# Will this change to a Trainium2 kernel pass its check?

The kernel runs 3 model parts in a row (vith, stable3, phimoe) on the 8 cores of one Trainium2 chip. It is written with Tile and Bass and kept as a source tree under src/, which a build step joins into one file. The check builds it, runs it in the instruction-level simulator with the race detector on, and compares the outputs with a reference. The source before the change passes.

## The change

~~~diff
--- a/src/common/sections.py
+++ b/src/common/sections.py
@@ -4,12 +4,12 @@
         "qkT P w_o w_up w_down own b_o b_down xo got mix mT h2 h2T x1 all2 h2r hid0 hid1 part0 part1 part2 inbox y0 n1 nT row3 "
         "bcol rows4 angles raw3 w3 tmp3 alln hn w_o3 gates gates_f chosen chosen_b count route pick pick_g back gates_all "
         "chosen_all w_gate0 w_gate1 w_gate1b w_upm cs sn P3a0 P3a1 P3b0 P3b1 part3 qkT3 qk3 v3 mix3 inbox3 mT3 rot turn "
-        "w_dn_b backs0 backs1 "
+        "w_dn_b backs "
     ).split(),
     "second": (
         "eye low lowT sel colf eps st mv rcp y0 row3 rows4 w3 hn w_o3 pick w_gate0 w_gate1 w_gate1b w_upm cs sn P3a0 P3a1 "
-        "P3b0 P3b1 part3 y1 qkT3 qk3 v3 mix3 inbox3 mT3 rot turn w_dn_b w_dn_a h hall y1b hid_rows sg hid4 hxT yx backs0 "
-        "backs1 res inbox4 y2 "
+        "P3b0 P3b1 part3 y1 qkT3 qk3 v3 mix3 inbox3 mT3 rot turn w_dn_b w_dn_a h hall y1b hid_rows sg hid4 hxT yx backs "
+        "res inbox4 y2 "
     ).split(),
 }
 def tiles(k, name):
--- a/src/phimoe/finish.py
+++ b/src/phimoe/finish.py
@@ -12,12 +12,12 @@
     s, T, pe, dve = k.s, k.t, k.pe, k.dve
     out = k.pd[d % 2][:, 0, :256]
     if i == 0:
-        pe.wait_ge(s.r_b, 2 * GAIN)
+        pe.wait_ge(s.r_b, GAIN)
         pe.wait_ge(s.r_m, GAIN)
         dve.wait_ge(s.r_res, GAIN)
     pe.wait_ge(s.d_free, max(d - 1, 0))
     for r in range(8):
-        op = pe.matmul(out, (T.backs0, T.backs1)[i][:, r, :], T.inbox4[:, r, :], start=r == 0, stop=r == 7)
+        op = pe.matmul(out, T.backs[:, r, i * 128 : i * 128 + 128], T.inbox4[:, r, :], start=r == 0, stop=r == 7)
     op.then_inc(s.d_full, 1)
     dve.wait_ge(s.d_full, d + 1)
     dve.tensor_tensor(T.y2[:, i], out, T.res[:, i], OP.add).then_inc(s.d_free, 1)
--- a/src/phimoe/plan.py
+++ b/src/phimoe/plan.py
@@ -25,9 +25,8 @@
     "sg": (48128, (128, 448), F32, 8, 8),
     "hid4": (29696, (128, 4, 128), BF, 8, 8),
     "hxT": (25600, (128, 16, 128), BF, 8, 8),
-    "yx": (53504, (128, 2048), BF, 8, 9),
-    "backs0": (50944, (128, 8, 128), BF, 6, 9),
-    "backs1": (162816, (128, 8, 128), BF, 6, 9),
+    "yx": (16384, (128, 2048), BF, 8, 9),
+    "backs": (50944, (128, 8, 256), BF, 6, 9),
     "inbox4": (200576, (128, 8, 256), BF, 8, 9),
     "res": (198528, (128, 2, 256), BF, 7, 9),
     "y2": (199552, (128, 2, 256), BF, 8, 9),
--- a/src/phimoe/route.py
+++ b/src/phimoe/route.py
@@ -50,9 +50,7 @@
     dve.tensor_copy(T.back[:], flipped(k.pd[d % 2])).then_inc(s.d_free, 1)
     return d + 1
 def send(k):
-    T = k.t
-    for i, backs in enumerate((T.backs0, T.backs1)):
-        push(k, backs[:], T.back[:, i * 128 : i * 128 + 128], k.s.r_b, k.s.t_y, repeat="R p n -> S p R n")
+    push(k, k.t.backs[:], k.t.back[:], k.s.r_b, k.s.t_y, repeat="R p n -> S p R n")
 def flipped(slot):
     return slot[:, 0, :128].bitcast(BF)
 def flip_back(k, slot):
--- a/src/schedule.py
+++ b/src/schedule.py
@@ -8,7 +8,7 @@
 def settle(k):
     s, pool = k.s, k.pool
     vith_sends = (s.t_mix, 2), (s.t_h2, 3), (s.t_n, 2), (s.t_p0, 2), (s.t_p1, 2), (s.t_p2, 2)
-    other_sends = (s.t_q0, 4), (s.t_q1, 4), (s.t_h, 1), (s.t_m, 1), (s.t_y, 9), (s.t_cr, 3), (s.hello, 1)
+    other_sends = (s.t_q0, 4), (s.t_q1, 4), (s.t_h, 1), (s.t_m, 1), (s.t_y, 8), (s.t_cr, 3), (s.hello, 1)
     for sem, n in vith_sends + other_sends:
         pool.wait_ge(sem, SENT * n)
 def store(k, out, src):
--- a/src/stable3/plan.py
+++ b/src/stable3/plan.py
@@ -11,7 +11,7 @@
     "alln": (190336, (128, 2, 8, 10, 32), BF, 4, 6),
     "hn": (200576, (128, 10, 512), BF, 4, 7),
     "w_o3": (16384, (128, 3, 2560), BF, 5, 7),
-    "P3a0": (53504, (128, 2, 384), BF, 5, 7),
+    "P3a0": (162816, (128, 2, 384), BF, 5, 7),
     "P3a1": (55040, (128, 2, 384), BF, 5, 7),
     "P3b0": (56576, (128, 2, 512), BF, 5, 7),
     "P3b1": (186496, (128, 2, 512), BF, 6, 7),
--- a/src/vith/plan.py
+++ b/src/vith/plan.py
@@ -14,7 +14,7 @@
     "P": (16384, (128, 2, 6, 768), BF, 1, 1),
     "w_o": (75776, (128, 10, 1280), BF, 0, 2),
     "w_up": (139776, (128, 10, 640), BF, 0, 4),
-    "w_down": (152576, (128, 5, 1280), BF, 0, 5),
+    "w_down": (152576, (128, 5, 1280), BF, 0, 4),
     "own": (165376, (96, 1280), BF, 0, 2),
     "b_o": (205696, (96, 1280), BF, 0, 2),
     "b_down": (208256, (96, 1280), BF, 0, 3),
@@ -27,7 +27,7 @@
     "x1": (178816, (96, 1280), F32, 2, 6),
     "all2": (16384, (128, 3, 8, 10, 2, 16), BF, 2, 4),
     "h2r": (183936, (128, 2, 1280), BF, 2, 3),
-    "hid0": (50944, (128, 5, 256), BF, 3, 5),
+    "hid0": (50944, (128, 5, 256), BF, 3, 4),
     "hid1": (53504, (128, 5, 256), BF, 3, 4),
     "part0": (56064, (128, 1280), BF, 3, 4),
     "part1": (58624, (128, 1280), BF, 3, 6),
~~~

## Review

The diff merges backs0 and backs1 into one tile, moves yx to 16384 and P3a0 to 162816, and shortens w_down and hid0 by one phase. Which files does src/ hold, so that the plans and the code of each phase can be opened?

~~~text
$ wc -l src/*
    1 src/NAME
  206 src/build.py
   28 src/common/arena.py
   51 src/common/consts.py
   12 src/common/exchange.py
    7 src/common/flip.py
   19 src/common/fold.py
   12 src/common/kernel.py
   21 src/common/norm.py
   21 src/common/sections.py
   21 src/common/sems.py
   38 src/common/softmax.py
   11 src/common/stream.py
    6 src/common/types.py
   12 src/common/warm.py
   13 src/main.py
    5 src/phimoe/config.py
  112 src/phimoe/experts.py
   28 src/phimoe/finish.py
   49 src/phimoe/further.py
   54 src/phimoe/load.py
   14 src/phimoe/norm.py
   24 src/phimoe/order.py
   44 src/phimoe/plan.py
   62 src/phimoe/route.py
   50 src/schedule.py
   39 src/stable3/attend.py
    1 src/stable3/config.py
   27 src/stable3/finish.py
   21 src/stable3/load.py
  106 src/stable3/order.py
   45 src/stable3/out_proj.py
   32 src/stable3/plan.py
   75 src/stable3/qkv.py
   35 src/stable3/weights.py
   35 src/vith/attend.py
    3 src/vith/config.py
   27 src/vith/embed.py
   40 src/vith/finish.py
   50 src/vith/load.py
   59 src/vith/mlp.py
   75 src/vith/norm2.py
  192 src/vith/order.py
   47 src/vith/out_proj.py
   43 src/vith/plan.py
   40 src/vith/prep.py
   32 src/vith/qkv.py
 1945 total
~~~

The listing gave 1945 lines, with plans under vith, stable3 and phimoe and one arena file under common. How does src/common/arena.py turn an offset into memory, and what does it do with two phase numbers?

~~~text
$ cat -n src/common/arena.py | sed -n '1,28p'
1	from concourse import mybir
2	from src.common.consts import TENSORS as CONSTS
3	from src.phimoe.plan import TENSORS as PHIMOE
4	from src.stable3.plan import TENSORS as STABLE3
5	from src.vith.plan import TENSORS as VITH
6	BASE, END = 16640, 229344
7	TABLE = {**CONSTS, **VITH, **STABLE3, **PHIMOE}
8	def size(shape, dtype):
9	    n = mybir.dt.size(dtype)
10	    for d in shape[1:]:
11	        n *= d
12	    return n
13	def check_plan():
14	    rows = [(o, o + size(sh, dt), a, b, n) for n, (o, sh, dt, a, b) in TABLE.items()]
15	    for i, (lo, hi, a, b, n) in enumerate(rows):
16	        assert lo % 32 == 0 and BASE + hi <= END, (n, lo, hi)
17	        for lo2, hi2, a2, b2, m in rows[:i]:
18	            assert hi <= lo2 or hi2 <= lo or b < a2 or b2 < a, f"{n} {lo}-{hi} phases {a}-{b} and {m} {lo2}-{hi2} phases {a2}-{b2}"
19	def place(k):
20	    check_plan()
21	    nc = k.nc
22	    k.close.enter_context(nc.sbuf_tensor("arena", [128, END - BASE], mybir.dt.uint8))
23	    k.t = type("Tensors", (), {})()
24	    for name, (offset, shape, dtype, _, _) in TABLE.items():
25	        setattr(k.t, name, nc.alloc_sbuf_tensor_at(name, list(shape), dtype, offset=BASE + offset))
26	    k.pa, k.pd = ([nc.alloc_psum_tensor(f"{r}{i}", [128, 2, 512], mybir.dt.float32) for i in range(2)] for r in ("pa", "pd"))
27	def deep(k, a):
28	    return (k.pa[0], k.pd[0], k.pa[1], k.pd[1])[a % 4], max(a - 3, 0)
~~~

The listing named src/schedule.py at 50 lines. In which order does it run the sections, and what does settle wait for?

~~~text
$ cat -n src/schedule.py | sed -n '1,50p'
1	from src.common.exchange import PAIR_GAIN, SENT
2	from src.common.sections import finished, marked
3	from src.common.types import BF
4	from src.phimoe import further
5	from src.phimoe import order as phimoe
6	from src.stable3 import order as stable3
7	from src.vith import order as vith
8	def settle(k):
9	    s, pool = k.s, k.pool
10	    vith_sends = (s.t_mix, 2), (s.t_h2, 3), (s.t_n, 2), (s.t_p0, 2), (s.t_p1, 2), (s.t_p2, 2)
11	    other_sends = (s.t_q0, 4), (s.t_q1, 4), (s.t_h, 1), (s.t_m, 1), (s.t_y, 9), (s.t_cr, 3), (s.hello, 1)
12	    for sem, n in vith_sends + other_sends:
13	        pool.wait_ge(sem, SENT * n)
14	def store(k, out, src):
15	    k.nc.sync.dma_start(out=out, in_=src, cond=k.pid == 0)
16	def store_rows(k, out, rows, c):
17	    store(k, *(x.rearrange("(a b c) n -> b a (c n)", b=16, c=c) for x in (out, rows[:, :])))
18	def run(k):
19	    tc, nc, s, outs = k.tc, k.nc, k.s, k.outs
20	    y0 = nc.dram_tensor("y0_all", [768, 1280], BF, addr_space="Shared")
21	    y1 = [nc.dram_tensor(f"y1_{g}", [256, 2560], BF, addr_space="Shared") for g in range(2)]
22	    y2 = [nc.dram_tensor(f"y2_{i}", [128, 2048], BF, addr_space="Shared") for i in range(2)]
23	    done = {(s.r_y00, PAIR_GAIN): [y0[:, :]], (s.r_y01, PAIR_GAIN): [y0[:, :]]}
24	    with tc.tile_critical(name="first", done=done):
25	        a, d = vith.front(k)
26	        a, d = vith.attention(k, a, d)
27	        a, d = vith.owner(k, a, d)
28	        a, d = vith.mlp_groups(k, a, d)
29	        a, d = stable3.first(k, a, d, y0)
30	        done |= marked(k, "first")
31	    store_rows(k, outs[0], y0, 4)
32	    tc.no_sync_barrier()
33	    done = {(s.r_y10, PAIR_GAIN): [y1[0][:, :]], (s.r_y11, PAIR_GAIN): [y1[1][:, :]]}
34	    done |= {(s.r_y20, PAIR_GAIN): [y2[0][:, :]], (s.r_y21, PAIR_GAIN): [y2[1][:, :]]}
35	    with tc.tile_critical(name="second", done=done):
36	        a, d = stable3.second(k, a, d, y1[0])
37	        k.sp.wait_ge(s.t_q1, 4 * SENT)
38	        a, d = phimoe.first_pass(k, a, d, y1[1])
39	        a, d = phimoe.output(k, a, d, y2)
40	        settle(k)
41	        done |= finished(k, "second", a, d)
42	    for g in range(2):
43	        store_rows(k, outs[1][256 * g : 256 * g + 256, :], y1[g], 2)
44	    for i in range(2):
45	        store_rows(k, outs[2][128 * i : 128 * i + 128, :], y2[i], 2)
46	    (count,) = nc.values_load_multi_w_load_instructions(
47	        k.t.count[0:1, 0:1], min_val=0, max_val=256, skip_runtime_bounds_check_because="a count of 256 tokens", bass_reorder=False
48	    )[1]
49	    further.passes(k, count, y2, outs[2])
50	    k.close.close()
~~~

The listing named src/stable3/plan.py at 32 lines. Which tiles of this plan share bytes with the moved P3a0, the merged backs or the moved yx?

~~~text
$ cat -n src/stable3/plan.py | sed -n '1,32p'
1	from src.common.types import BF, F32
2	TENSORS = {
3	    "row3": (9856, (128, 2, 480), BF, 2, 7),
4	    "bcol": (11776, (128, 20, 32), BF, 0, 2),
5	    "cs": (15616, (128, 4, 20), BF, 0, 7),
6	    "sn": (15776, (128, 4, 20), BF, 0, 7),
7	    "angles": (15936, (128, 2, 4, 10), BF, 0, 7),
8	    "raw3": (101376, (128, 3, 2, 10, 320), BF, 0, 3),
9	    "w3": (31744, (128, 10, 3, 320), BF, 2, 7),
10	    "tmp3": (195456, (128, 2, 960), F32, 2, 3),
11	    "alln": (190336, (128, 2, 8, 10, 32), BF, 4, 6),
12	    "hn": (200576, (128, 10, 512), BF, 4, 7),
13	    "w_o3": (16384, (128, 3, 2560), BF, 5, 7),
14	    "P3a0": (53504, (128, 2, 384), BF, 5, 7),
15	    "P3a1": (55040, (128, 2, 384), BF, 5, 7),
16	    "P3b0": (56576, (128, 2, 512), BF, 5, 7),
17	    "P3b1": (186496, (128, 2, 512), BF, 6, 7),
18	    "qkT3": (133120, (128, 8, 512), BF, 5, 7),
19	    "qk3": (141312, (128, 4, 8, 128), BF, 5, 7),
20	    "v3": (149504, (128, 4, 4, 81), BF, 5, 7),
21	    "part3": (152576, (128, 2, 2560), BF, 6, 7),
22	    "y1": (178816, (96, 2560), BF, 7, 9),
23	    "y1b": (20480, (96, 2560), BF, 8, 9),
24	    "mix3": (4768, (128, 4, 384), BF, 4, 7),
25	    "inbox3": (165376, (128, 2, 2560), BF, 5, 9),
26	    "mT3": (175616, (128, 2, 3, 128), BF, 5, 7),
27	    "rot": (210816, (128, 2, 8, 20), F32, 5, 7),
28	    "turn": (2848, (128, 2, 8, 20), F32, 5, 7),
29	}
30	SMALL = ["g_s", "b_s", "cos", "sin"]
31	EARLY = ["q0", "q1", "k0", "k1", "v0", "v1"]
32	LATE = ["w_o30", "w_o31", "w_o32"]
~~~

The arena asserts that offsets are multiples of 32, that tiles end within END, and that two tiles with common bytes have disjoint phases; backs 50944-55040, P3a0 162816-164352 and yx 16384-20480 satisfy it. Open hazards: backs over hid0, hid1; yx over w_o3; P3a0 over w_down; the counts of r_b and t_y. Where are these named?

~~~text
$ grep -rnE 'backs|r_b\b|t_y\b|hid0|hid1|w_down|P3a|\byx\b|T\.w_o3|\.back\b|d_yx|g_yx|r_yx' src
src/main.py:10:    spec |= {"vith_w_down": rows, "stable3_w_o": rows}
src/stable3/plan.py:14:    "P3a0": (53504, (128, 2, 384), BF, 5, 7),
src/stable3/plan.py:15:    "P3a1": (55040, (128, 2, 384), BF, 5, 7),
src/stable3/finish.py:23:    push(k, dst, k.t.y1[32:64, :], k.s.r_y10, k.s.t_y, repeat="R (i p) n -> S i R p n", sizes={"i": 2})
src/stable3/finish.py:27:    push(k, dst, k.t.y1b[64:96, :], k.s.r_y11, k.s.t_y, repeat="R (i p) n -> S i R p n", sizes={"i": 2})
src/stable3/out_proj.py:28:            op = pe.matmul(ps[:, u, :320], T.mT3[:, i % 2, j, :], T.w_o3[:, j, lo : lo + 320], start=j == 0, stop=j == 2)
src/stable3/attend.py:9:    return ((T.P3a0, T.P3a1), (T.P3b0, T.P3b1))[i % 2][b]
src/schedule.py:11:    other_sends = (s.t_q0, 4), (s.t_q1, 4), (s.t_h, 1), (s.t_m, 1), (s.t_y, 9), (s.t_cr, 3), (s.hello, 1)
src/common/sections.py:4:        "qkT P w_o w_up w_down own b_o b_down xo got mix mT h2 h2T x1 all2 h2r hid0 hid1 part0 part1 part2 inbox y0 n1 nT row3 "
src/common/sections.py:6:        "chosen_all w_gate0 w_gate1 w_gate1b w_upm cs sn P3a0 P3a1 P3b0 P3b1 part3 qkT3 qk3 v3 mix3 inbox3 mT3 rot turn "
src/common/sections.py:7:        "w_dn_b backs0 backs1 "
src/common/sections.py:10:        "eye low lowT sel colf eps st mv rcp y0 row3 rows4 w3 hn w_o3 pick w_gate0 w_gate1 w_gate1b w_upm cs sn P3a0 P3a1 "
src/common/sections.py:11:        "P3b0 P3b1 part3 y1 qkT3 qk3 v3 mix3 inbox3 mT3 rot turn w_dn_b w_dn_a h hall y1b hid_rows sg hid4 hxT yx backs0 "
src/common/sections.py:12:        "backs1 res inbox4 y2 "
src/common/sems.py:16:    "r_n1", "r_n2", "r_h", "r_b", "r_res",
src/common/sems.py:18:    "t_mix", "t_h2", "t_n", "t_h", "t_y", "t_cr",
src/vith/mlp.py:8:    return (k.t.hid0, k.t.hid1)[g % 2]
src/vith/mlp.py:32:    pe.wait_ge(s.ld[N["w_down"] % 16], 16 * (N["w_down"] // 16 + 1))
src/vith/mlp.py:44:                op = pe.matmul(ps[:, h, :320], hidden(k, g)[:, f, i * 128 : i * 128 + 128], T.w_down[:, f, lo : lo + 320], start=f == 0, stop=f == HID - 1)
src/vith/plan.py:17:    "w_down": (152576, (128, 5, 1280), BF, 0, 5),
src/vith/plan.py:30:    "hid0": (50944, (128, 5, 256), BF, 3, 5),
src/vith/plan.py:31:    "hid1": (53504, (128, 5, 256), BF, 3, 4),
src/vith/plan.py:43:THIRD = ["w_up", "w_down"]
src/vith/finish.py:21:    push(k, dst, src, (k.s.r_y00, k.s.r_y01)[u > 0], k.s.t_y, repeat="R (i p) n -> S i R p n", sizes={"i": 2 * groups})
src/vith/load.py:50:    load(k, "w_down", k.t.w_down[:], k.ins["vith_w_down"].rearrange("(p j) n -> p j n", p=128))
src/phimoe/experts.py:110:        (eng.copy if eng is k.act else eng.tensor_copy)(k.t.yx[:, c * 512 : c * 512 + 512], slot[:, 0, :]).then_inc(free, 1)
src/phimoe/route.py:50:    dve.tensor_copy(T.back[:], flipped(k.pd[d % 2])).then_inc(s.d_free, 1)
src/phimoe/route.py:54:    for i, backs in enumerate((T.backs0, T.backs1)):
src/phimoe/route.py:55:        push(k, backs[:], T.back[:, i * 128 : i * 128 + 128], k.s.r_b, k.s.t_y, repeat="R p n -> S p R n")
src/phimoe/plan.py:28:    "yx": (53504, (128, 2048), BF, 8, 9),
src/phimoe/plan.py:29:    "backs0": (50944, (128, 8, 128), BF, 6, 9),
src/phimoe/plan.py:30:    "backs1": (162816, (128, 8, 128), BF, 6, 9),
src/phimoe/finish.py:6:    push(k, k.t.res[:], k.t.y1[ROWS, :2048], k.s.r_res, k.s.t_y, rearrange="R (i p) (S n) -> S (R p) i n", sizes={"i": 2, "S": 8})
src/phimoe/finish.py:10:    push(k, k.t.inbox4[:], k.t.yx[:], k.s.r_m, k.s.t_m, rearrange="R p (S n) -> S p R n", sizes={"S": 8})
src/phimoe/finish.py:15:        pe.wait_ge(s.r_b, 2 * GAIN)
src/phimoe/finish.py:20:        op = pe.matmul(out, (T.backs0, T.backs1)[i][:, r, :], T.inbox4[:, r, :], start=r == 0, stop=r == 7)
src/phimoe/finish.py:28:    push(k, dst, k.t.y2[:, i], (k.s.r_y20, k.s.r_y21)[i], k.s.t_y, repeat="R p n -> S p R n")
src/phimoe/load.py:39:    t, w = k.t, k.ins["phimoe_w_down"]
src/phimoe/load.py:46:    t, w = k.t, k.ins["phimoe_w_down"]
~~~

Those lines put yx copies at src/phimoe/experts.py line 110 and the pushes of back at src/phimoe/route.py line 55, but do not show where back is sent. Which section sends back, and what precedes it there?

~~~text
$ cat -n src/stable3/order.py | sed -n '80,106p'
80	    def third_rows(a, d):
81	        return a, vith_order.fold(k, 2, d)
82	    a, d = pair(k, 0, a, d, v=second_rows, values=second_columns, last=third_rows)
83	    phimoe_load.late_b(k, d)
84	    k.pool.wait_ge(k.s.d_free, d)
85	    for u, n in ((1, 2), (0, 1)):
86	        vith_finish.send_rows(k, y0, u, n)
87	    route.send(k)
88	    return a, d
89	def second(k, a, d, y1):
90	    rows = []
91	    def fold(a, d):
92	        a = finish.fold_rows(k, 0, len(rows), a)
93	        rows.append(a)
94	        if len(rows) == 2:
95	            finish.give_credit(k, a)
96	            phimoe_finish.send_input(k, a)
97	        return a, d
98	    def norm(a, d):
99	        phimoe_norm.root(k, 9, rows)
100	        return a, d
101	    def send(a, d):
102	        phimoe_norm.send(k, 9)
103	        return a, d
104	    a, d = pair(k, 2, a, d, qk=fold, scores=fold, weights=norm, values=send)
105	    finish.send_first(k, y1, rows[1])
106	    return a, d
~~~

Line 44 of src/vith/mlp.py reads hidden(k, g) and w_down on pe. Which groups use hid0, and which increment marks the last read of hid0, hid1 and w_down?

~~~text
$ cat -n src/vith/mlp.py | sed -n '1,59p'
1	from src.common.consts import col
2	from src.common.exchange import GAIN, SENT, scatter_tile
3	from src.common.stream import N
4	from src.common.types import FN
5	from src.vith.config import HID, KT
6	from src.vith.norm2 import first_group
7	def hidden(k, g):
8	    return (k.t.hid0, k.t.hid1)[g % 2]
9	def part(k, m):
10	    return ((k.t.part0[:], k.s.t_p0), (k.t.part1[:], k.s.t_p1), (k.t.part2[:], k.s.t_p2))[m % 3]
11	def up(k, g, u, f, a, d):
12	    s, T, pe = k.s, k.t, k.pe
13	    ps = k.pa[a % 2][:, 0, :256]
14	    if f == 0:
15	        if g:
16	            pe.wait_ge((s.r_h21, s.r_h22)[g - 1], GAIN)
17	        pe.wait_ge(s.ld[N["w_up"] % 16], 16 * (N["w_up"] // 16 + 1))
18	    pe.wait_ge(s.a_free, max(a - 1, 0))
19	    for j in range(KT):
20	        if g == f == 0 and j in (0, 4, 8):
21	            pe.wait_ge((s.a_free, s.d_free)[j > 0], (a, d - 1, d)[j // 4])
22	        tokens = T.all2[:, u, :, j].rearrange("p r i q -> p i r q") if g else first_group(k)[:, j]
23	        op = pe.matmul(ps, T.w_up[:, j, f::HID], tokens, start=j == 0, stop=j == KT - 1)
24	    op.then_inc(s.a_full, 1)
25	    k.act.wait_ge(s.a_full, a + 1)
26	    k.act.activation(hidden(k, g)[:, f, :], ps, FN.Gelu_apprx_tanh, bias=col(k, "b_up", f)).then_inc(s.a_free, 1)
27	    return a + 1
28	def down(k, g, i, a, d, after_a, between=None):
29	    s, T, pe = k.s, k.t, k.pe
30	    m = 2 * g + i
31	    room, sent = part(k, m)
32	    pe.wait_ge(s.ld[N["w_down"] % 16], 16 * (N["w_down"] // 16 + 1))
33	    for c in range(2):
34	        if c and between:
35	            d = between(d)
36	        eng, free, full, n, ring = ((k.act, s.a_free, s.a_full, a, k.pa), (k.dve, s.d_free, s.d_full, d, k.pd))[c]
37	        ps = ring[n % 2]
38	        pe.wait_ge(free, max(n - 1, 0))
39	        for h in range(2):
40	            lo = c * 640 + h * 320
41	            for f in range(HID):
42	                if c == h == 0:
43	                    pe.wait_ge(s.a_free, after_a - HID + 1 + f)
44	                op = pe.matmul(ps[:, h, :320], hidden(k, g)[:, f, i * 128 : i * 128 + 128], T.w_down[:, f, lo : lo + 320], start=f == 0, stop=f == HID - 1)
45	        op.then_inc(full, 1)
46	        eng.wait_ge(full, n + 1)
47	        if m >= 3:
48	            eng.wait_ge(sent, SENT * (m // 3))
49	        out = room[:, c * 640 : c * 640 + 640].rearrange("p (h n) -> p h n", h=2)
50	        (eng.copy if eng is k.act else eng.tensor_copy)(out, ps[:, :, :320]).then_inc(free, 1)
51	    return a + 1, d + 1
52	def send(k, g, i, after_a, after_d):
53	    s = k.s
54	    room, sent = part(k, 2 * g + i)
55	    if g == 2 and i == 0:
56	        k.pool.wait_ge(s.cr0, GAIN)
57	    k.pool.wait_ge(s.a_free, after_a)
58	    k.pool.wait_ge(s.d_free, after_d)
59	    scatter_tile(k, k.t.inbox[:, 1 - g % 2, i], room, (s.r_in0, s.r_in1)[g % 2], sent)
~~~

Line 110 of src/phimoe/experts.py writes yx. Which engines copy into yx in down, and which matmuls of down stand before these copies?

~~~text
$ cat -n src/phimoe/experts.py | sed -n '76,112p'
76	    k.dve.memset(k.t.hid4[:64, 3, 64:], 0.0)
77	def gates(k, a, d):
78	    s, T, pe, act, slot = k.s, k.t, k.pe, k.act, k.pa[a % 2]
79	    landed(k, "up17")
80	    for q, (free, n) in enumerate(((s.a_free, a - 1), (s.d_free, d - 1), (s.a_free, a), (s.d_free, d))):
81	        pe.wait_ge(free, n)
82	        op = multiply(k, unit_pieces(k, slot, "gate", range(4 * q, 4 * q + 4)))
83	    op.then_inc(s.a_full, 1)
84	    act.wait_ge(s.a_full, a + 1)
85	    act.activation(T.sg[:], slot[:, 0, :UNITS], FN.Silu).then_inc(s.a_free, 1)
86	    return a + 1
87	def hidden(k, d, after_a):
88	    s, T, pe, dve = k.s, k.t, k.pe, k.dve
89	    pe.wait_ge(s.d_free, max(d - 1, 0))
90	    multiply(k, unit_pieces(k, k.pd[d % 2], "up")).then_inc(s.d_full, 1)
91	    dve.wait_ge(s.a_free, after_a)
92	    dve.wait_ge(s.d_full, d + 1)
93	    dve.tensor_tensor(T.hid_rows[:, :UNITS], T.sg[:], k.pd[d % 2][:, 0, :UNITS], OP.mult).then_inc(s.d_free, 1)
94	    return d + 1
95	def units(k, d):
96	    s = k.s
97	    k.pe.wait_ge(s.d_free, d)
98	    flip_units(k, k.pd[d % 2]).then_inc(s.d_full, 1)
99	    k.dve.wait_ge(s.d_full, d + 1)
100	    flipped_units(k, k.dve.tensor_copy, k.pd[d % 2]).then_inc(s.d_free, 1)
101	    return d + 1
102	def down(k, a, d):
103	    landed(k, "dn13")
104	    k.pe.wait_ge(k.s.d_free, d)
105	    for c in range(4):
106	        eng, free, full, n, slot = ring(k, c + 1, a, d)
107	        k.pe.wait_ge(free, max(n - 1, 0))
108	        multiply(k, down_pieces(k, slot, c)).then_inc(full, 1)
109	        eng.wait_ge(full, n + 1)
110	        (eng.copy if eng is k.act else eng.tensor_copy)(k.t.yx[:, c * 512 : c * 512 + 512], slot[:, 0, :]).then_inc(free, 1)
111	        a, d = a + c % 2, d + (c % 2 == 0)
112	    return a, d
~~~

src/stable3/order.py lines 83 to 87 send back after pool waits d_free, with one push of GAIN after the change. What precedes this on pool in mlp_groups, and when does the last down of hid0 and hid1 stand there?

~~~text
$ cat -n src/vith/order.py | sed -n '139,192p'
139	    norm2.add_bias(k, 6)
140	    some = k.t.raw3[:, 0, 0].rearrange("p j c -> p (j c)")[:, :512]
141	    warm.keep_d(k, d, some, 12)
142	    warm.table(k, FN.Gelu_apprx_tanh)
143	    for j in range(4, 6):
144	        weights.combine(k, j)
145	    a, d = norm2.first_columns(k, a, d)
146	    k.pe.wait_ge(k.s.a_free, a - 1)
147	    for _ in range(3):
148	        k.pe.matmul(k.pa[a % 2][:, 0, :], k.t.eye[:], some, start=True, stop=True)
149	    return a, d
150	def fold(k, g, d):
151	    d = finish.fold_group(k, g, d)
152	    finish.give_credit(k, g, d)
153	    return d
154	def mlp_groups(k, a, d):
155	    for f in range(HID):
156	        a = mlp.up(k, 0, GROUPS[0], f, a, d)
157	    weights.combine(k, 6)
158	    phimoe_load.middle(k, a)
159	    held = a
160	    for i in range(2):
161	        a, d = mlp.down(k, 0, i, a, d, held)
162	        mlp.send(k, 0, i, a, d)
163	    for f in range(HID):
164	        a = mlp.up(k, 1, GROUPS[1], f, a, d)
165	        if f % 2 == 0:
166	            weights.combine(k, 7 + f // 2)
167	    held = a
168	    sends = []
169	    for i in range(2):
170	        a, d = mlp.down(k, 1, i, a, d, held, None if i else lambda d: fold(k, 0, d))
171	        if i == 0:
172	            finish.norm_group(k, 7, 0, d)
173	        sends.append((i, a, d))
174	    for f in range(HID):
175	        a = mlp.up(k, 2, GROUPS[2], f, a, d)
176	        if f == 0:
177	            d = finish.flip_group(k, 7, 0, d)
178	            for i, *held in sends:
179	                mlp.send(k, 1, i, *held)
180	            route.choose(k, d)
181	        if f == 2:
182	            d = route.places(k, d)
183	    stable3_load.late(k, a)
184	    phimoe_load.middle_b(k)
185	    qkv3.order_tokens(k, 0)
186	    qkv3.prepare(k, a)
187	    d = route.first_pass(k, d)
188	    held = a
189	    for i in range(2):
190	        a, d = mlp.down(k, 2, i, a, d, held)
191	        mlp.send(k, 2, i, a, d)
192	    return a, d
~~~

The reads of hid0 and hid1 are the matmuls of src/vith/mlp.py line 44, so the merged backs needs an order between cores. Which waits does src/vith/finish.py put before the fold of a group?

~~~text
$ cat -n src/vith/finish.py | sed -n '1,40p'
1	from src.common import norm
2	from src.common.exchange import GAIN, credit, push
3	from src.common.flip import blocks, flip
4	from src.common.fold import fold
5	from src.vith.config import GROUPS
6	def fold_group(k, g, d):
7	    s, T = k.s, k.t
8	    u = GROUPS[g]
9	    rows = slice(32 * u, 32 * u + 32)
10	    k.pe.wait_ge(s.cst_d, 2)
11	    k.dve.wait_ge(s.xo, 2)
12	    add, out = (lambda c, x=x: x[rows, 320 * c : 320 * c + 320] for x in (T.x1, T.y0))
13	    return fold(k, d, T.inbox[:, 1 - g % 2], 0, 320, (s.r_in0, s.r_in1)[g % 2], 2 * GAIN * (g // 2 + 1), add, out)
14	def give_credit(k, g, after_d):
15	    k.pool.wait_ge(k.s.d_free, after_d)
16	    if g == 0:
17	        credit(k, k.s.cr0)
18	def send_rows(k, y0, u, groups):
19	    dst = y0[256 * u : 256 * (u + groups), :].rearrange("(i r p) n -> i r p n", r=8, p=16)
20	    src = k.t.y0[32 * u : 32 * (u + groups), :]
21	    push(k, dst, src, (k.s.r_y00, k.s.r_y01)[u > 0], k.s.t_y, repeat="R (i p) n -> S i R p n", sizes={"i": 2 * groups})
22	def norm_group(k, n, g, after_d):
23	    u = GROUPS[g]
24	    rows = slice(32 * u, 32 * u + 32)
25	    k.dve.wait_ge(k.s.d_free, after_d)
26	    x, out = k.t.y0[rows, :], k.t.n1[rows, :]
27	    norm.root(k, n, rows, norm.part(k, n, x, rows, 1280, range(4)))
28	    norm.center(k, n, x, rows, out)
29	def flip_group(k, n, g, d):
30	    s, T, u = k.s, k.t, GROUPS[g]
31	    rows = slice(32 * u, 32 * u + 32)
32	    out = blocks(k.pd[d % 2], 10, 32)
33	    k.pe.wait_ge(s.n_xn, n + 1)
34	    k.pe.wait_ge(s.d_free, max(d - 1, 0))
35	    flip(k, out, T.n1[:], rows, range(10), 10).then_inc(s.d_full, 1)
36	    k.dve.wait_ge(s.d_full, d + 1)
37	    k.dve.tensor_copy(T.nT[:, g], out).then_inc(s.d_free, 1)
38	    k.pool.wait_ge(s.d_free, d + 1)
39	    push(k, T.alln[:, g], T.nT[:, g], (s.r_n1, s.r_n2)[g], s.t_n, repeat="R p j n -> S p R j n")
40	    return d + 1
~~~

src/stable3/order.py line 82 passes the fold of group 2 to pair 0 as last=, before pool waits d_free. Does src/common/fold.py make pe wait on the inbox semaphore, and does its d_free cover that wait?

~~~text
$ cat -n src/common/fold.py | sed -n '1,19p'
1	from src.common.types import OP
2	def chunk(c):
3	    return slice(32 * c, 32 * c + 32)
4	def sums(k, slot, inbox, lo, width, last=True):
5	    for i in range(2):
6	        for c in range(4):
7	            cols = slice(lo + c * width, lo + c * width + width)
8	            op = k.pe.matmul(slot[chunk(c), 0, :width], k.t.sel[:, i, :], inbox[:, i, cols], start=i == 0, stop=i == 1 and last)
9	    return op
10	def fold(k, d, inbox, lo, width, recv, arrivals, add, out):
11	    s, pe, dve, slot = k.s, k.pe, k.dve, k.pd[d % 2]
12	    pe.wait_ge(recv, arrivals)
13	    pe.wait_ge(s.d_free, max(d - 1, 0))
14	    sums(k, slot, inbox, lo, width).then_inc(s.d_full, 1)
15	    dve.wait_ge(s.d_full, d + 1)
16	    for c in range(4):
17	        op = dve.tensor_tensor(out(c), slot[chunk(c), 0, :width], add(c), OP.add)
18	    op.then_inc(s.d_free, 1)
19	    return d + 1
~~~

The last lines showed that fold makes pe wait for the inbox before the matmuls behind d_free. Open: whether one push of 128 by 256 BF16 meets a descriptor limit. Also unread: the memory tracking of Tile. Does the changed kernel pass?

## Verdict

1. The change merges two back pushes into one and moves yx and P3a0.
2. Placement: backs is 50944-55040, P3a1 starts at 55040; P3a0 is 162816-164352, after part3 (152576+10240) and before inbox3 (165376); yx is 16384-20480, y1b starts at 20480. check_plan holds with w_down and hid0 ending at 4.
3. Remote backs over hid0, hid1: route.send follows pool's wait on d_free (stable3/order.py 84), which includes fold of group 2. That fold waits r_in0 for 4*GAIN, hence both group 2 scatters of each core; mlp.send issues each after a_free and d_free of its own down, the second after those of the last down, and group 1 stands earlier on pe. Ordered.
4. yx over w_o3: act and dve copy after experts.down matmuls, behind out_proj on pe. Ordered.
5. Counts: r_b gets one push, GAIN. t_y: two y0 rows, one back, y1, y1b, res, two y2, sum 8, matching settle.
6. src/phimoe/finish.py reads backs[:, r, i*128:...], the same columns as before.
7. Most weight: step 3, closed. Open: descriptor limits of the larger push and Tile's tracking, unread; the push of yx into inbox4 has the same 128 by 8 by 256 destination, so a refusal is unlikely.

Forecast: passes.

## The check

~~~text
tile_stack_vith_stable3_phimoe.py: 45 modules, 1782 lines
Relative error of output 0 in the simulator: 3.503e-03
Relative error of output 1 in the simulator: 5.013e-03
Relative error of output 2 in the simulator: 6.032e-03
1 passed
~~~

## What the pass rests on

The check gave 1 passed, which leaves the unread descriptor limit without effect here. The safety of the merged backs rests on sending it only after the pe reads of the group 2 down on every core, which the fold of group 2 covers. Does the kernel fail when the push stands before the group 2 down, with its source still guarded by d_free?

The position of route.send after pair 0 keeps the remote write of backs (50944-55040) behind the fold of group 2, which needs the partials of all 8 cores and so the end of their matmuls over hid0 (50944-53504). Placed after route.first_pass, the push stands before the group 2 down. No wait then orders the incoming bytes with the pe reads of hid0 in that down, so the race detector should stop the run with RaceCondition.

~~~diff
--- a/src/stable3/order.py
+++ b/src/stable3/order.py
@@ -84,7 +84,6 @@
     k.pool.wait_ge(k.s.d_free, d)
     for u, n in ((1, 2), (0, 1)):
         vith_finish.send_rows(k, y0, u, n)
-    route.send(k)
     return a, d
 def second(k, a, d, y1):
     rows = []
--- a/src/vith/order.py
+++ b/src/vith/order.py
@@ -185,6 +185,8 @@
     qkv3.order_tokens(k, 0)
     qkv3.prepare(k, a)
     d = route.first_pass(k, d)
+    k.pool.wait_ge(k.s.d_free, d)
+    route.send(k)
     held = a
     for i in range(2):
         a, d = mlp.down(k, 2, i, a, d, held)
~~~

The build should pass and the run should stop with a RaceCondition between a remote write of backs and an access to hid0 in 50944-53504; less likely, the read check reports conflicting bytes of hid0 first.

~~~text
tile_stack_vith_stable3_phimoe.py: 45 modules, 1783 lines
E   concourse.bass_interp.WorkerRaceCondition: Worker process crashed during simulation: 1 (exit code 1), 2 (exit code 1), 3 (exit code 1), 4 (exit code 1)
E   Worker 1 raised bass_rust.RaceCondition: Multi-core race on timed_kernel/backs_195: prior op issued by core 0, current op issued by core 0 (detected on core 0)
E   WRITE(timed_kernel/backs_195) without proper synchronization with prior op READ(timed_kernel/hid0_136) which is core 0 PE instruction #881, but this WRITE is only synchronized with core 0 PE instructions through #865.
E   Prior Instruction I-2054 :  PE Matmult out=[dt.float32@pd1_set+512:[[1024, 128], [1, 320]]] in=[dt.bfloat16@timed_kernel/w_down_123_set+960:[[6400, 128], [1, 320]], dt.bfloat16@timed_kernel/hid0_136_set:[[1280, 128], [1, 128]]] start_tensor_calc=True stop_tensor_calc=False tile_size=(128, 128) tile_position=(0, 0)  layer=timed_kernel
E   Current Instruction I-2027 :  PL RemoteDMABroadcastHostgenTriggerAnt wait:S[d_free]>=35 out=[dt.bfloat16@timed_kernel/backs_195_set:[[2048, 128], [1, 2048]]] in=[dt.bfloat16@timed_kernel/back_181_set:[[256, 128], [1, 256]]] contiguous_bytes=512 remote_sem=135 remote_sem_name=r_b local_sem_update=SyncUpdate(sync_type='semaphore', id=147, ant_name='t_y', update_mode='sem-add-imm', update_value=16, update_reg=None) src_stride_d=0 src_stride_i=262144 src_stride_j=0 dst_stride_s=512 dst_stride_i=262144 dst_stride_j=0 dim_i=128 dim_j=1 dst_shared=False cce=0 cce_dtype=0 replica_group_size=8 port_peer_only=False  layer=timed_kernel
E   Prior READ AP: PhysicalAccessPattern(ap=[[1280, 128], [1, 128]], offset=0, dtype=dt.bfloat16, dynamic_ap_info=None, memref='timed_kernel/hid0_136', memsetref='timed_kernel/hid0_136_set', shape_register=None, bass_ap=None)
E   Current WRITE AP: PhysicalAccessPattern(ap=[[2048, 128], [1, 256]], offset=0, dtype=dt.bfloat16, dynamic_ap_info=None, memref='timed_kernel/backs_195', memsetref='timed_kernel/backs_195_set', shape_register=None, bass_ap=None)
E   Shadow view of prior READ:934
E   Shadow view of current WRITE:889
E   Prior Instruction Traceback:
E     File "test_sim_stack_vith_stable3_phimoe.py", line 1161, in test_tile_stack_vith_stable3_phimoe
E       _rtest()
E     File "test_sim_stack_vith_stable3_phimoe.py", line 867, in test_tile_stack_vith_stable3_phimoe
E       _ret = tile_stack_vith_stable3_phimoe_kernel(tc, ins, outs)
E     File "src/main.py:13, in tile_stack_vith_stable3_phimoe_kernel
E       schedule__run(common_kernel__open_kernel(tc, ins, outs))
E     File "src/schedule.py:28, in schedule__run
E       a, d = vith_order__mlp_groups(k, a, d)
E     File "src/vith/order.py:192, in vith_order__mlp_groups
E       a, d = vith_mlp__down(k, 2, i, a, d, held)
E     File "src/vith/mlp.py:44, in vith_mlp__down
E       op = pe.matmul(ps[:, h, :320], vith_mlp__hidden(k, g)[:, f, i * 128 : i * 128 + 128], T.w_down[:, f, lo : lo + 320], start=f == 0, stop=f == vith_config__HID - 1)
E   Current Instruction Traceback:
E     File "test_sim_stack_vith_stable3_phimoe.py", line 1161, in test_tile_stack_vith_stable3_phimoe
E       _rtest()
E     File "test_sim_stack_vith_stable3_phimoe.py", line 867, in test_tile_stack_vith_stable3_phimoe
E       _ret = tile_stack_vith_stable3_phimoe_kernel(tc, ins, outs)
E     File "src/main.py:13, in tile_stack_vith_stable3_phimoe_kernel
E       schedule__run(common_kernel__open_kernel(tc, ins, outs))
E     File "src/schedule.py:28, in schedule__run
E       a, d = vith_order__mlp_groups(k, a, d)
E     File "src/vith/order.py:189, in vith_order__mlp_groups
E       phimoe_route__send(k)
E     File "src/phimoe/route.py:53, in phimoe_route__send
E       common_exchange__push(k, k.t.backs[:], k.t.back[:], k.s.r_b, k.s.t_y, repeat="R p n -> S p R n")
E     File "src/common/exchange.py:8, in common_exchange__push
E       k.pool.remote_dma_broadcast_einops(dst, src, recv, sent, **pattern)
E     File "concourse/bass.py", line 830, in remote_dma_broadcast_einops
E   caused by RuntimeError: in instruction I-2027: OpDebugInfo(OpDebugInfoData { op_name: None, tensorizer_id: None, filename: Some("tile_stack_vith_stable3_phimoe.py"), lineno: Some(261), bass_funcname: Some("common_exchange__push"), kernel_name: Some("test_tile_stack_vith_stable3_phimoe:timed_kernel"), 
E   (The other workers' errors are in this exception's `raised`, and on stderr.)
1 failed
~~~

## Why

In src/stable3/order.py, route.send stands after pair 0, which gets the fold of group 2 as last=. That fold makes pe wait for r_in0 to reach 4*GAIN, so the group 2 partials computed from hid0 have arrived before pool, waiting on d_free, pushes into the merged backs at 50944-55040. With the push after route.first_pass instead, the run ended in a RaceCondition: a write of backs against a pe read of hid0 in the group 2 down, both issued by core 0. That probe moved the push before down and fold together, so it does not isolate the fold or the order between different cores; no run isolates hid1, P3a0, yx or the counts. In these runs, the push of back into bytes shared with hid0 held after the group 2 fold and failed before the group 2 down.

Read before the verdict: src/common/arena.py:1-28, src/schedule.py:1-50, src/stable3/plan.py:1-32, src/stable3/order.py:80-106, src/vith/mlp.py:1-59, src/phimoe/experts.py:76-112, src/vith/order.py:139-192, src/vith/finish.py:1-40, src/common/fold.py:1-19.
